# Will this change to a Trainium2 kernel pass its check?

The kernel runs 3 model parts in a row (fastc, vitl, phimoe) on the 8 cores of one Trainium2 chip. It is written with Tile and Bass and kept as a source tree under src/, which a build step joins into one file. The check builds it, runs it in the instruction-level simulator with the race detector on, and compares the outputs with a reference. The source before the change passes.

## The change

~~~diff
--- a/src/fastc/ffn.py
+++ b/src/fastc/ffn.py
@@ -13,7 +13,7 @@
     _, rstd = norm.feature_norm(k, tag, norm.chunks_of(x), bank, k.tile("mean512"), idle, scaled=(h[:, :, 0:n], f["gain"]), between=ready)
     switch(k, SILU)
     return h, rstd
-def run(k, f, h, rstd, per_bank, down=None):
+def run(k, f, h, rstd, per_bank, second):
     nc, n, tag = k.nc, f["n"], f["tag"]
     hid, z, b = (k.tile(f"{s}_{tag}") for s in ("hid", "z", "b"))
     ups, total = k.columns[f["b_up"]], c.HID // 128
@@ -41,23 +41,26 @@
             act = nc.scalar.activation(hid[:, m + i, :], out[:, i, :], ACT.Silu, bias=bias[:, i : i + 1])
         flags.up("feed_hidden", act)
     tiles, early = [hid, z, b, rstd, ups[0]], [h, *(k.tile(f"{f['up'].name}{i}") for i in range(f["up"].pieces))]
-    if down is None:
-        feed.run(groups, products, empty, [], None, tiles, early)
-        return
-    out, sums = down[0], [k.arena.banks(i) for i in down[1]]
-    xh = k.tile("xh")
-    def step(m, j):
-        mm = nc.tensor.matmul(sums[m][:, 0:n], lhsT=f["down"].at(k, j, m * 128, m * 128 + 128), rhs=hid[:, j, :], start=j == 0, stop=j == total - 1)
-        if j == total - 1:
-            flags.up("feed_summed", mm)
-    def finish():
-        for m in range(c.CH):
-            flags.wait(nc.vector, "feed_summed", m + 1)
-            flags.up("feed_out", nc.vector.scalar_tensor_tensor(out[m][:], sums[m][:, 0:n], 0.5, xh[:, m, :], OP.mult, OP.add))
-    order = [(m, j) for j in range(total - TAIL) for m in range(c.CH)] + [(m, j) for m in range(c.CH) for j in range(total - TAIL, total)]
-    steps = [(j // per_bank + 1, lambda m=m, j=j: step(m, j)) for m, j in order]
-    tiles += [out[-1], xh, *sums, *(k.tile(f"{f['down'].name}{i}") for i in range(f["down"].pieces))]
-    feed.run(groups, products, empty, steps, finish, tiles, early, out[:-1])
+    steps, finish, more, outs = second(feed, lambda j: j // per_bank + 1)
+    feed.run(groups, products, empty, steps, finish, [*tiles, *more], early, outs)
+def down(k, f, out, banks):
+    nc, n, total = k.nc, f["n"], c.HID // 128
+    hid, xh, sums = k.tile(f"hid_{f['tag']}"), k.tile("xh"), [k.arena.banks(i) for i in banks]
+    def stage(feed, need):
+        def step(m, j):
+            lhs = f["down"].at(k, j, m * 128, m * 128 + 128)
+            mm = nc.tensor.matmul(sums[m][:, 0:n], lhsT=lhs, rhs=hid[:, j, :], start=j == 0, stop=j == total - 1)
+            if j == total - 1:
+                feed.f.up("feed_summed", mm)
+        def finish():
+            for m in range(c.CH):
+                feed.f.wait(nc.vector, "feed_summed", m + 1)
+                feed.f.up("feed_out", nc.vector.scalar_tensor_tensor(out[m][:], sums[m][:, 0:n], 0.5, xh[:, m, :], OP.mult, OP.add))
+        order = [(m, j) for j in range(total - TAIL) for m in range(c.CH)] + [(m, j) for m in range(c.CH) for j in range(total - TAIL, total)]
+        steps = [(need(j), lambda m=m, j=j: step(m, j)) for m, j in order]
+        tiles = [out[-1], xh, *sums, *(k.tile(f"{f['down'].name}{i}") for i in range(f["down"].pieces))]
+        return steps, finish, tiles, out[:-1]
+    return stage
 def residual(k, x, f):
     half, xh = k.tile("half_b"), k.tile("xh")
     k.nc.vector.tensor_scalar(half[:], k.cols(f["b_down"], c.CH), 0.5, None, OP.mult)
--- a/src/fastc/leave.py
+++ b/src/fastc/leave.py
@@ -13,16 +13,31 @@
 def residual(k, turned):
     for (part, _, n), ps in zip(PARTS, turned):
         k.nc.vector.scalar_tensor_tensor(k.tile(f"res_{part}")[:], k.tile("b_row")[0:n, :], 0.5, ps[0:n, :], OP.mult, OP.add)
-def finish(k, which, hid, ring):
-    nc = k.nc
-    part, at, n = PARTS[which]
+def first(k, bank):
+    nc, hid, res, ps = k.nc, k.tile("hid_f2"), k.tile("res_b"), k.arena.banks(bank)
+    _, at, n = PARTS[0]
+    def stage(feed, need):
+        def step(j):
+            mm = nc.tensor.matmul(ps[0:n, :], lhsT=hid[:, j, at : at + n], rhs=c.W_F2DOWN.at(k, j, 0, c.D), start=j == 0, stop=j == 15)
+            if j == 15:
+                feed.f.up("feed_summed", mm)
+        def finish():
+            feed.f.wait(nc.vector, "feed_summed", 1)
+            feed.f.up("feed_out", nc.vector.scalar_tensor_tensor(res[:], ps[0:n, :], 0.5, res[:], OP.mult, OP.add))
+        weights = [k.tile(f"{c.W_F2DOWN.name}{i}") for i in range(c.W_F2DOWN.pieces)]
+        return [(need(j), lambda j=j: step(j)) for j in range(16)], finish, [res, ps, *weights], ()
+    return stage
+def second(k, ring):
+    _, at, n = PARTS[1]
+    res, ps = k.tile("res_a"), ring.next()
+    held_rows(k, ps[0:n, :], lambda j: k.tile("hid_f2")[:, j, at : at + n], lambda j: c.W_F2DOWN.at(k, j, 0, c.D), 16)
+    k.nc.vector.scalar_tensor_tensor(res[:], ps[0:n, :], 0.5, res[:], OP.mult, OP.add)
+def norm_out(k, which):
+    part, _, n = PARTS[which]
     res, y0 = k.tile(f"res_{part}"), k.tile(f"y0_{part}")
-    ps = ring.next()
-    held_rows(k, ps[0:n, :], lambda j: hid[:, j, at : at + n], lambda j: c.W_F2DOWN.at(k, j, 0, c.D), 16)
-    nc.vector.scalar_tensor_tensor(res[:], ps[0:n, :], 0.5, res[:], OP.mult, OP.add)
     mean, rstd = norm.row_stats(k, f"r{part}", res[:], k.tile("eps5"))
-    nc.vector.scalar_tensor_tensor(res[:], res[:], mean, k.tile("g_out")[0:n, :], OP.subtract, OP.mult)
-    nc.vector.scalar_tensor_tensor(y0[:], res[:], rstd, k.tile("b_out")[0:n, :], OP.mult, OP.add)
+    k.nc.vector.scalar_tensor_tensor(res[:], res[:], mean, k.tile("g_out")[0:n, :], OP.subtract, OP.mult)
+    k.nc.vector.scalar_tensor_tensor(y0[:], res[:], rstd, k.tile("b_out")[0:n, :], OP.mult, OP.add)
 def send(k):
     gather.rows(k, [(k.tile(f"y0_{p}")[:], k.tile(f"y0_all_{p}")) for p in "ba"])
 def store(k):
--- a/src/schedule.py
+++ b/src/schedule.py
@@ -35,8 +35,7 @@
         bufs = consts.plan("start", "p_out") + f_plan.bufs() + v_plan.bufs() + p_plan.bufs()
         k = Ctx(tc, ins, outs, stack, bufs, STAGES)
         with tc.manual_schedule():
-            fastc(k)
-            vitl(k)
+            vitl(k, fastc(k))
             phimoe(k)
 def fastc(k):
     ar = k.arena
@@ -59,7 +58,7 @@
     h = f_ffn.normed(k, k.tile("x0"), f_config.FFN1, high, lambda: turn(k, "early", high), (0, 4, 0))
     f_ffn.residual(k, k.tile("x0"), f_config.FFN1)
     x1 = [k.tile(f"x1_{m}") for m in range(f_config.CH)]
-    f_ffn.run(k, f_config.FFN1, *h, 2, (x1, [4, 5, 6, 7]))
+    f_ffn.run(k, f_config.FFN1, *h, 2, f_ffn.down(k, f_config.FFN1, x1, [4, 5, 6, 7]))
     k.stream.gate(switch(k, LOGS))
     f_load.qkv_weights(k)
     v_load.first(k)
@@ -94,23 +93,27 @@
     ar.enter("f2")
     turned = f_leave.turn(k, k.tile("x3"), Ring(ar, [6, 7]))
     h = f_ffn.normed(k, k.tile("x3"), f_config.FFN2, Ring(ar, [4, 5]), idle=(0, 3, 6))
-    f_ffn.run(k, f_config.FFN2, *h, 3)
+    f_leave.residual(k, turned)
+    v_fold.column(k)
+    f_ffn.run(k, f_config.FFN2, *h, 3, f_leave.first(k, 5))
     switch(k, LOGS)
-    f_leave.residual(k, turned)
     ar.enter("leave")
     k.exchange.open(k.tile("vx_all"), parts=2)
-    f_leave.finish(k, 0, k.tile("hid_f2"), high)
-    v_fold.biases(k, low)
+    f_leave.norm_out(k, 0)
+    biases = v_fold.biases(k, low)
     warm(k, 8, 3)
-def vitl(k):
+    return biases
+def vitl(k, biases):
     ar = k.arena
     low, high, wide = Ring(ar, [0, 1, 2, 3]), Ring(ar, [4, 5, 6, 7]), Ring(ar, [6, 7])
     ar.enter("v_in")
     switch(k, LOGS)
     v_qkv.spread(k, low)
+    biases()
     v_fold.weights(k, range(3, 4))
     v_qkv.constants(k)
-    f_leave.finish(k, 1, k.tile("hid_f2"), low)
+    f_leave.second(k, low)
+    f_leave.norm_out(k, 1)
     f_leave.send(k)
     v_mix.residual(k)
     warm(k, 8, 3)
--- a/src/vitl/fold.py
+++ b/src/vitl/fold.py
@@ -6,12 +6,13 @@
         nc.gpsimd.tensor_scalar(half[:, 0, :], raw[:, c.IN + j, :], k.col("v_g_a", c.IN + j), None, OP.mult)
         nc.gpsimd.tensor_scalar(half[:, 1, :], raw[:, j, :], k.col("v_g_a", j), None, OP.mult)
         nc.gpsimd.tensor_tensor(out[:, j, :], half[:, 0, :], half[:, 1, :], OP.add)
+def column(k):
+    k.nc.vector.tensor_copy(k.tile("vb_col")[:], k.cols("v_b_a", c.CH))
 def biases(k, ring):
     nc, raw, b = k.nc, k.tile("vw_raw"), k.tile("vb_col")
-    nc.vector.tensor_copy(b[:], k.cols("v_b_a", c.CH))
     ps = ring.next()
     for i in range(3):
         for j in range(c.CH):
             nc.tensor.matmul(ps[:, i : i + 1], lhsT=raw[:, j, i * 128 : i * 128 + 128], rhs=b[:, j : j + 1], start=j == 0, stop=j == c.CH - 1)
-    nc.vector.tensor_tensor(k.tile("vb_qkv")[:], ps[:, 0:3], k.cols("v_b_q", 3), OP.add)
+    return lambda: nc.vector.tensor_tensor(k.tile("vb_qkv")[:], ps[:, 0:3], k.cols("v_b_q", 3), OP.add)
 
--- a/src/vitl/plan.py
+++ b/src/vitl/plan.py
@@ -7,8 +7,8 @@
         Buf("vw_raw", [P, c.CH, 384], BF16, "f1", "v_in"),
         Buf("vw_half", [P, 2, 384], F32, "attn", "v_in"),
         Buf("vw_qkv", [P, c.IN, 384], BF16, "attn", "v_attn"),
-        Buf("vb_col", [P, c.CH], BF16, "leave", "leave"),
-        Buf("vb_qkv", [P, 3], F32, "leave", "v_attn"),
+        Buf("vb_col", [P, c.CH], BF16, "f2", "leave"),
+        Buf("vb_qkv", [P, 3], F32, "v_in", "v_attn"),
         Buf("vx_n", [P, c.HALF], BF16, "v_in", "v_in"),
         Buf("vx_own", [P, c.IN, c.OWN], BF16, "v_in", "v_in"),
         Buf("vx_all", [P, 8, c.IN, c.OWN], BF16, "leave", "v_attn"),
~~~

## Review

The diff moves the second feed-forward's output rows of PARTS[0] into the steps and finish that f_ffn.run passes to feed.run, splits v_fold.biases and hands its closure from fastc to vitl across a stage change. Which stages, banks and rings does src/schedule.py set around these calls before the change?

~~~text
$ cat -n src/schedule.py | sed -n '28,107p'
28	from src.vitl import mix as v_mix
29	from src.vitl import mlp as v_mlp
30	from src.vitl import plan as v_plan
31	from src.vitl import qkv as v_qkv
32	STAGES = ["start", "f1", "qkv", "attn", "mix", "conv", "f2", "leave", "v_in", "v_attn", "v_mix", "v_up", "v_down", "v_leave", "p_in", "p_attn", "p_out"]
33	def run(tc, ins, outs):
34	    with ExitStack() as stack:
35	        bufs = consts.plan("start", "p_out") + f_plan.bufs() + v_plan.bufs() + p_plan.bufs()
36	        k = Ctx(tc, ins, outs, stack, bufs, STAGES)
37	        with tc.manual_schedule():
38	            fastc(k)
39	            vitl(k)
40	            phimoe(k)
41	def fastc(k):
42	    ar = k.arena
43	    low, high, one = Ring(ar, [0, 1, 2, 3]), Ring(ar, [4, 5, 6, 7]), Ring(ar, [7])
44	    f_load.first_weights(k)
45	    pid = f_load.window(k)
46	    started = switch(k, LOGS)
47	    f_load.vectors(k, "early", f_config.EARLY, k.nc.sync)
48	    f_rope.load(k, pid)
49	    f_conv.edges(k, pid)
50	    consts.make(k)
51	    f_load.turn_window(k, low)
52	    k.stream.gate(started)
53	    f_load.second_weights(k)
54	    f_load.early_weights(k)
55	    ar.enter("f1")
56	    f_qkv.constants(k)
57	    k.exchange.open(*f_qkv.landing(k))
58	    f_rope.copies(k)
59	    h = f_ffn.normed(k, k.tile("x0"), f_config.FFN1, high, lambda: turn(k, "early", high), (0, 4, 0))
60	    f_ffn.residual(k, k.tile("x0"), f_config.FFN1)
61	    x1 = [k.tile(f"x1_{m}") for m in range(f_config.CH)]
62	    f_ffn.run(k, f_config.FFN1, *h, 2, (x1, [4, 5, 6, 7]))
63	    k.stream.gate(switch(k, LOGS))
64	    f_load.qkv_weights(k)
65	    v_load.first(k)
66	    f_load.vectors(k, "late", f_config.LATE, k.nc.sync)
67	    v_load.vectors(k)
68	    f_load.rows(k)
69	    f_qkv.weights(k)
70	    ar.enter("qkv")
71	    f_rope.turn(k, low)
72	    f_qkv.normed(k, x1, high)
73	    f_qkv.project(k, low, high)
74	    f_qkv.send(k)
75	    turn(k, "late", low)
76	    turn(k, "vitl", low)
77	    warm(k, 4, 3)
78	    ar.enter("attn")
79	    k.stream.gate(f_qkv.place(k))
80	    f_load.late_weights(k)
81	    k.exchange.open(k.tile("mix_got"))
82	    f_conv.diagonals(k)
83	    v_fold.weights(k, range(3))
84	    f_attend.run(k)
85	    ar.enter("mix")
86	    f_mix.send(k)
87	    f_mix.pair(k)
88	    f_mix.project(k, x1, k.tile("x2"), low)
89	    ar.enter("conv")
90	    f_conv.gated(k, k.tile("x2"), high, low)
91	    v_load.second(k)
92	    out = f_conv.taps(k, low)
93	    f_conv.project(k, out, k.tile("x2"), k.tile("x3"), Ring(ar, [4, 5]), high)
94	    ar.enter("f2")
95	    turned = f_leave.turn(k, k.tile("x3"), Ring(ar, [6, 7]))
96	    h = f_ffn.normed(k, k.tile("x3"), f_config.FFN2, Ring(ar, [4, 5]), idle=(0, 3, 6))
97	    f_ffn.run(k, f_config.FFN2, *h, 3)
98	    switch(k, LOGS)
99	    f_leave.residual(k, turned)
100	    ar.enter("leave")
101	    k.exchange.open(k.tile("vx_all"), parts=2)
102	    f_leave.finish(k, 0, k.tile("hid_f2"), high)
103	    v_fold.biases(k, low)
104	    warm(k, 8, 3)
105	def vitl(k):
106	    ar = k.arena
107	    low, high, wide = Ring(ar, [0, 1, 2, 3]), Ring(ar, [4, 5, 6, 7]), Ring(ar, [6, 7])
~~~

Lines 94-104 showed f2 with the turned rows in Ring [6, 7], and biases taking low.next() in stage leave; lines after 107 were not shown. The diff calls f_ffn.run and feed.run: how does src/fastc/ffn.py order products, banks and waits?

~~~text
$ cat -n src/fastc/ffn.py | sed -n '1,70p'
1	from src.common import norm
2	from src.common.feed import Feed
3	from src.common.tables import SILU, switch
4	from src.common.types import ACT, OP
5	from src.fastc import config as c
6	TAIL = 4
7	def normed(k, x, f, bank, between=lambda: None, idle=(0, 4, 6)):
8	    nc, n, tag = k.nc, f["n"], f["tag"]
9	    h = k.tile(f"h_{tag}")
10	    def ready():
11	        between()
12	        nc.vector.tensor_copy(h[:, :, n : n + 1].rearrange("p c o -> p (c o)"), k.cols(f["bias"], c.CH))
13	    _, rstd = norm.feature_norm(k, tag, norm.chunks_of(x), bank, k.tile("mean512"), idle, scaled=(h[:, :, 0:n], f["gain"]), between=ready)
14	    switch(k, SILU)
15	    return h, rstd
16	def run(k, f, h, rstd, per_bank, down=None):
17	    nc, n, tag = k.nc, f["n"], f["tag"]
18	    hid, z, b = (k.tile(f"{s}_{tag}") for s in ("hid", "z", "b"))
19	    ups, total = k.columns[f["b_up"]], c.HID // 128
20	    feed = Feed(k, f"feed_{tag}", [0, 1, 2, 3])
21	    flags = feed.f
22	    span = lambda g: (g * per_bank, min(per_bank, total - g * per_bank))
23	    groups = -(-total // per_bank)
24	    def products(g, bank):
25	        m, count = span(g)
26	        for i in range(count):
27	            for j in range(c.CH):
28	                at = slice(i * (n + 1), (i + 1) * (n + 1))
29	                mm = nc.tensor.matmul(bank[:, at], lhsT=f["up"].at(k, j, (m + i) * 128, (m + i) * 128 + 128), rhs=h[:, j, :], start=j == 0, stop=j == c.CH - 1)
30	        return mm
31	    def empty(g, bank):
32	        m, count = span(g)
33	        ps = bank[:, 0 : count * (n + 1)].rearrange("p (m t) -> p m t", t=n + 1)
34	        bias, out = b[:, m : m + count], z[:, g % 2, 0:count, :]
35	        feed.made(nc.vector, g)
36	        flags.wait(nc.vector, "feed_hidden", g - 1)
37	        nc.vector.tensor_tensor(bias, ps[:, :, n : n + 1].rearrange("p m o -> p (m o)"), ups[0][:, ups[1] + m : ups[1] + m + count], OP.add)
38	        flags.up("feed_read", nc.vector.tensor_tensor(out, ps[:, :, 0:n], rstd[:].unsqueeze(1).to_broadcast([128, count, n]), OP.mult))
39	        flags.wait(nc.scalar, "feed_read", g + 1)
40	        for i in range(count):
41	            act = nc.scalar.activation(hid[:, m + i, :], out[:, i, :], ACT.Silu, bias=bias[:, i : i + 1])
42	        flags.up("feed_hidden", act)
43	    tiles, early = [hid, z, b, rstd, ups[0]], [h, *(k.tile(f"{f['up'].name}{i}") for i in range(f["up"].pieces))]
44	    if down is None:
45	        feed.run(groups, products, empty, [], None, tiles, early)
46	        return
47	    out, sums = down[0], [k.arena.banks(i) for i in down[1]]
48	    xh = k.tile("xh")
49	    def step(m, j):
50	        mm = nc.tensor.matmul(sums[m][:, 0:n], lhsT=f["down"].at(k, j, m * 128, m * 128 + 128), rhs=hid[:, j, :], start=j == 0, stop=j == total - 1)
51	        if j == total - 1:
52	            flags.up("feed_summed", mm)
53	    def finish():
54	        for m in range(c.CH):
55	            flags.wait(nc.vector, "feed_summed", m + 1)
56	            flags.up("feed_out", nc.vector.scalar_tensor_tensor(out[m][:], sums[m][:, 0:n], 0.5, xh[:, m, :], OP.mult, OP.add))
57	    order = [(m, j) for j in range(total - TAIL) for m in range(c.CH)] + [(m, j) for m in range(c.CH) for j in range(total - TAIL, total)]
58	    steps = [(j // per_bank + 1, lambda m=m, j=j: step(m, j)) for m, j in order]
59	    tiles += [out[-1], xh, *sums, *(k.tile(f"{f['down'].name}{i}") for i in range(f["down"].pieces))]
60	    feed.run(groups, products, empty, steps, finish, tiles, early, out[:-1])
61	def residual(k, x, f):
62	    half, xh = k.tile("half_b"), k.tile("xh")
63	    k.nc.vector.tensor_scalar(half[:], k.cols(f["b_down"], c.CH), 0.5, None, OP.mult)
64	    for m in range(c.CH):
65	        k.nc.vector.tensor_scalar(xh[:, m, :], x[:, m, :], half[:, m : m + 1], None, OP.add)
~~~

Those lines showed products on feed banks 0-3, hidden activations on scalar, and steps keyed by j // per_bank + 1; Feed comes from src/common/feed.py, line 2. How does feed.run order steps, finish, releases of tiles and waits on counts?

~~~text
$ cat -n src/common/feed.py | sed -n '1,80p'
1	NAMES = ["feed_" + n for n in ("made", "read", "hidden", "summed", "out")]
2	class Feed:
3	    def __init__(self, k, name, banks, frees="feed_read"):
4	        self.frees = frees
5	        self.k, self.name, self.f, self.banks = k, name, k.flags, [k.arena.banks(b) for b in banks]
6	    def run(self, groups, products, empty, steps, finish, tiles, early, outs=()):
7	        nc, f, done = self.k.nc, self.f, {}
8	        f.enter(NAMES)
9	        with self.k.tc.tile_critical(name=self.name, done=done):
10	            for g in range(groups):
11	                bank = self.banks[g % len(self.banks)]
12	                f.wait(nc.tensor, self.frees, g - len(self.banks) + 1)
13	                f.up("feed_made", products(g, bank))
14	                empty(g, bank)
15	            for need, emit in steps:
16	                f.wait(nc.tensor, "feed_hidden", need)
17	                emit()
18	            if finish:
19	                finish()
20	            f.close(done, {"feed_out" if finish else "feed_hidden": [*tiles, *self.banks], "feed_made": early})
21	            for i, tile in enumerate(outs):
22	                done[(f.sems["feed_out"], i + 1)] = [tile[:]]
23	    def made(self, engine, g):
24	        self.f.wait(engine, "feed_made", g + 1)
~~~

The diff takes banks through k.arena.banks(5) in f_leave.first and changes the planned first stages of vb_col and vb_qkv in src/vitl/plan.py; schedule.py line 42 gives k.arena the name ar. How does src/common/arena.py place tiles, start and end their lives, and build banks?

~~~text
$ cat -n src/common/arena.py | sed -n '1,80p'
1	from typing import NamedTuple
2	from src.common.types import F32, P, PSUM, width_of
3	SBUF_BYTES = 206 * 1024
4	BANK_BYTES = 2048
5	BANKS = 8
6	class Buf(NamedTuple):
7	    name: str
8	    shape: list
9	    dtype: object
10	    first: str
11	    last: str
12	    @property
13	    def nbytes(self):
14	        cells = 1
15	        for n in self.shape[1:]:
16	            cells *= n
17	        return -(-cells * width_of(self.dtype) // 32) * 32
18	def weight_bufs(w, first, last, dtype):
19	    each = lambda s, i: s if isinstance(s, str) else s[i]
20	    return [Buf(f"{w.name}{i}", w.shape(), dtype, each(first, i), each(last, i)) for i in range(w.pieces)]
21	def layout(bufs, stages):
22	    at = {s: i for i, s in enumerate(stages)}
23	    placed, where = [], {}
24	    order = sorted(bufs, key=lambda b: -b.nbytes * (1 + at[b.last] - at[b.first]))
25	    for b in order:
26	        lo, hi = at[b.first], at[b.last]
27	        assert lo <= hi, b
28	        busy = sorted((o, o + n) for o, n, f, l in placed if f <= hi and lo <= l)
29	        off = 0
30	        for start, end in busy:
31	            if off + b.nbytes <= start:
32	                break
33	            off = max(off, end)
34	        assert off + b.nbytes <= SBUF_BYTES, f"no room for {b.name}: {off} + {b.nbytes}"
35	        assert b.name not in where, b.name
36	        placed.append((off, b.nbytes, lo, hi))
37	        where[b.name] = off
38	    return where
39	class Arena:
40	    def __init__(self, tc, stack, bufs, stages):
41	        self.bufs = {b.name: b for b in bufs}
42	        self.where = layout(bufs, stages)
43	        self.sbuf = stack.enter_context(tc.tile_pool(name="arena", bufs=1))
44	        self.psum = stack.enter_context(tc.tile_pool(name="banks", bufs=1, space=PSUM))
45	        self.live, self.order, self.now = {}, list(stages), 0
46	    def enter(self, stage):
47	        assert self.order.index(stage) >= self.now, stage
48	        self.now = self.order.index(stage)
49	    def tile(self, name):
50	        b = self.bufs[name]
51	        span = self.order.index(b.first), self.order.index(b.last)
52	        assert span[0] <= self.now <= span[1], f"{name} used in stage {self.order[self.now]}, planned {b.first} to {b.last}"
53	        if name not in self.live:
54	            self.live[name] = self.sbuf.tile(b.shape, b.dtype, name=name, tag=name, offset=self.where[name])
55	        return self.live[name]
56	    def banks(self, first, count=1, dtype=F32):
57	        cols = count * BANK_BYTES // width_of(dtype)
58	        tag = f"bank{first}x{count}{dtype}"
59	        return self.psum.tile([P, cols], dtype, name=tag.replace(".", "_"), tag=tag, offset=first * BANK_BYTES)
60	class Ring:
61	    def __init__(self, arena, firsts, width=1):
62	        self.arena, self.firsts, self.width, self.turn = arena, list(firsts), width, 0
63	    def next(self, dtype=F32):
64	        first = self.firsts[self.turn % len(self.firsts)]
65	        self.turn += 1
66	        return self.arena.banks(first, self.width, dtype)
~~~

arena.py 56-66 showed a new PSUM tile per banks call, at offset first * BANK_BYTES, and rings advancing per next. The diff defers the vb_qkv read of a ring bank past v_qkv.spread: what banks does src/vitl/qkv.py take there?

~~~text
$ cat -n src/vitl/qkv.py | sed -n '1,60p'
1	from src.common import norm
2	from src.common.types import ACT, BF16, OP
3	from src.vitl import config as c
4	def constants(k):
5	    nc = k.nc
6	    nc.gpsimd.memset(k.tile("v_ext2")[:, :, :, c.HEAD : c.HEAD + 1], 1.0)
7	    for h in range(2):
8	        nc.gpsimd.memset(k.tile(f"v_q{h}")[c.HEAD :, :], 0.0)
9	        nc.gpsimd.memset(k.tile(f"v_k{h}")[c.HEAD :, :], 0.0)
10	        nc.gpsimd.memset(k.tile(f"v_k{h}")[c.HEAD : c.HEAD + 1, :], 1.0)
11	def spread(k, ring):
12	    nc, xn, own, al = k.nc, k.tile("vx_n"), k.tile("vx_own"), k.tile("vx_all")
13	    y0 = k.tile("y0_b")
14	    norm.row_apply(k, xn[:], y0[:], norm.row_stats(k, "v0", y0[:], k.tile("eps5")))
15	    ps = ring.next(BF16)
16	    for j in range(c.IN):
17	        nc.tensor.transpose(ps[:, j * 128 : j * 128 + 128], xn[:, j * 128 : j * 128 + 128], k.tile("eye")[:])
18	    nc.vector.tensor_copy(own[:].rearrange("p c t -> p (c t)"), ps[:, 0:512])
19	    for at in (slice(0, 2), slice(2, 4)):
20	        k.exchange.send([(al[:, :, at, :], own[:, at, :])], acquire=[al[:, :, at, :]], repeat="R p c t -> S p R c t")
21	def project(k, ring):
22	    nc, al, w = k.nc, k.tile("vx_all"), k.tile("vw_qkv")
23	    bias = k.tile("vb_qkv")
24	    jobs = [(half, i, name, ring.next()) for half in range(2) for i, name in enumerate("qk")]
25	    for part in (range(0, 2), range(2, c.IN)):
26	        for half, i, name, ps in jobs:
27	            for j in part:
28	                out = ps[:].rearrange("p (r t) -> p r t", t=c.OWN)
29	                mm = nc.tensor.matmul(out, lhsT=w[:, j, i * 128 : i * 128 + 128], rhs=al[:, half * 4 : half * 4 + 4, j, :], start=j == 0, stop=j == c.IN - 1)
30	    k.stream.gate(mm)
31	    for half, i, name, ps in jobs:
32	        tokens = slice(half * 512, half * 512 + 512)
33	        nc.scalar.activation(k.tile(f"v_{name}0")[0 : c.HEAD, tokens], ps[0 : c.HEAD, :], ACT.Identity, bias=bias[0 : c.HEAD, i : i + 1])
34	        nc.vector.tensor_scalar(k.tile(f"v_{name}1")[0 : c.HEAD, tokens], ps[c.HEAD :, :], bias[c.HEAD :, i : i + 1], None, OP.add)
35	def values(k):
36	    nc, al, w, v = k.nc, k.tile("vx_all"), k.tile("vw_qkv"), k.tile("v_ext2")
37	    def make(bank, half):
38	        for r in range(4):
39	            for j in range(c.IN):
40	                mm = nc.tensor.matmul(bank[:, r * 128 : r * 128 + 128], lhsT=al[:, half * 4 + r, j, :], rhs=w[:, j, 256:], start=j == 0, stop=j == c.IN - 1)
41	        return mm
42	    def put(bank, half):
43	        return nc.scalar.copy(v[:, half * 4 : half * 4 + 4, :, 0 : c.HEAD], bank[:].rearrange("p (r h d) -> p r h d", r=4, h=2))
44	    return [(lambda bank, half=half: make(bank, half), lambda bank, half=half: put(bank, half)) for half in range(2)]
~~~

Which call sites over src/ advance a ring by next or take a bank by banks, so that the number of turns of fastc's low before v_fold.biases can be counted? Schedule.py line 43 creates that ring; whether vb_qkv's bank meets spread depends on it.

~~~text
$ grep -rnE '\.next\(|arena\.banks\(|ar\.banks\(|def warm|def turn' src
src/vitl/mix.py:17:        ps = ring.next()
src/vitl/mix.py:30:        ps = ring.next(BF16)
src/vitl/mlp.py:14:    sums = [k.arena.banks(b) for b in (6, 7)]
src/vitl/fold.py:12:    ps = ring.next()
src/vitl/qkv.py:15:    ps = ring.next(BF16)
src/vitl/qkv.py:24:    jobs = [(half, i, name, ring.next()) for half in range(2) for i, name in enumerate("qk")]
src/common/params.py:21:def turn(k, group, bank):
src/common/params.py:24:    ps = bank.next(BF16)
src/common/norm.py:16:    ps = bank.next()
src/common/norm.py:36:    ps = bank.next()
src/common/norm.py:59:    ps = ring.next()
src/common/warm.py:1:def warm(k, count, bank):
src/common/warm.py:2:    zero, ps = k.tile("zero"), k.arena.banks(bank)
src/common/arena.py:66:        return self.arena.banks(first, self.width, dtype)
src/common/feed.py:5:        self.k, self.name, self.f, self.banks = k, name, k.flags, [k.arena.banks(b) for b in banks]
src/common/attention.py:16:        self.slots = [k.arena.banks(b, 1) for b in range(4)] if many else [k.arena.banks(b, 2) for b in (0, 2)]
src/common/attention.py:17:        self.t_ring, self.o, self.r = [k.arena.banks(b) for b in (4, 5)], k.arena.banks(6), k.arena.banks(7)
src/common/attention.py:69:    def turned(self, u):
src/common/attention.py:158:    def turn(self, g):
src/common/exchange.py:12:    def turn_over(self, pairs, pattern, **how):
src/phimoe/leave.py:7:        ps = ring.next()
src/phimoe/leave.py:13:        ps = ring.next()
src/phimoe/leave.py:21:    ps = ring.next()
src/phimoe/prepare.py:7:        ps = ring.next(BF16)
src/phimoe/attend.py:5:    ps = ring.next()
src/phimoe/attend.py:11:    rows = ring.next()
src/phimoe/attend.py:29:    ps = ring.next(BF16)
src/phimoe/attend.py:35:    ps = ring.next()
src/phimoe/qkv.py:7:    ps = ring.next()
src/phimoe/qkv.py:19:    ps = ring.next()
src/phimoe/qkv.py:25:    turned = ring.next()
src/phimoe/qkv.py:32:    ps = ring.next()
src/fastc/mix.py:18:        ps = ring.next()
src/fastc/rope.py:20:def turn(k, ring):
src/fastc/rope.py:22:    ps = ring.next(BF16)
src/fastc/leave.py:6:def turn(k, x, ring):
src/fastc/leave.py:9:        out.append(ring.next())
src/fastc/leave.py:20:    ps = ring.next()
src/fastc/conv.py:33:            ps = ring.next()
src/fastc/conv.py:52:        ps = ring.next()
(48 lines in all)
~~~

qkv.py 15 showed spread taking next of vitl's fresh low, bank 0, and warm.py 2 takes bank 3 right after biases, so a deferred read of vb_qkv's bank is open if fastc's low stands at 0 or 3 modulo 4. Other hazards: bank 5, feed counts, vb_col placement. Where does src/fastc/qkv.py advance that ring?

~~~text
$ grep -rnE 'ring|\.next|bank|^def |^    for |^        for |\blow\b|\bhigh\b|\bps = ' src/fastc/qkv.py
7:def constants(k):
14:def weights(k):
15:    for at, w in ((0, c.W_Q), (c.HEAD, c.W_K)):
18:def landing(k):
20:def normed(k, x, bank):
22:    cen, rstd = norm.feature_norm(k, "a", [t[:] for t in x], bank, k.tile("mean512"))
23:    for at, src, n in ((0, c.HALO, c.A), (c.A, c.WIN_A + c.HALO, c.B)):
26:    for i in range(c.CH):
28:def project(k, ring, ring_v):
33:        ps = cut(ring.next(), hi - lo)
34:        for h in range(lo, hi):
36:        for h in range(lo, hi):
45:        ps = cut(ring.next(), n)
51:        ps = cut(ring_v.next(), hi - lo)
52:        for i in range(lo, hi):
68:def send(k):
71:def place(k):
73:    for x, name in ((1, "k_aug"), (0, "q_aug")):
74:        for part, first, n in PARTS:
81:def turn_values(k):
83:    def make(bank):
84:        for b in range(10):
86:            out = bank[:, 0:320].bitcast(BF16)[:, b * c.HEAD : b * c.HEAD + c.HEAD]
89:    def put(bank):
90:        return k.nc.scalar.copy(v[:, :, 0 : c.HEAD], bank[:, 0:320].bitcast(BF16).rearrange("p (b d) -> p b d", d=c.HEAD))
~~~

The grep listed conv.py lines 33 and 52 with a next each but was cut at 40 of 48 lines. How many turns do gated and taps, given low by schedule.py lines 90 and 92, take from that ring?

~~~text
$ cat -n src/fastc/conv.py | sed -n '12,80p'
12	    row = table[bass.ds(pid, 1), :].rearrange("o e -> (o e)").partition_broadcast(128)
13	    k.stream.load([k.tile("edge")], [(k.tile("edge")[:], row)], k.nc.scalar)
14	def diagonals(k):
15	    diag, eye = k.tile("tap_diag"), k.tile("eye")
16	    for i in range(c.TAPS * c.CH):
17	        k.nc.gpsimd.tensor_scalar(diag[:, i, :], eye[:], k.col("taps", i), 0.5, OP.mult, OP.mult)
18	def gated(k, x, bank, ring):
19	    nc, h, glu, n = k.nc, k.tile("h_c"), k.tile("glu"), c.WIN
20	    half, gate, value, both = k.tile("half_b"), k.tile("gate"), k.tile("value"), k.tile("b_glu")
21	    folded = []
22	    fold = lambda: folded.append(norm.fold_bias(k, both, c.W_PW1, "b_c", "b_pw1", ring))
23	    _, rstd = norm.feature_norm(k, "c", norm.chunks_of(x), bank, k.tile("mean512"), (0, 1, 0), scaled=(h, "g_c"), between=fold)
24	    switch(k, SILU)
25	    folded[0]()
26	    nc.vector.tensor_scalar(half[:], both[:, c.CH :], 0.5, None, OP.mult)
27	    edge, e = k.tile("edge"), c.HALO
28	    def mask(m):
29	        for i, at in ((0, 0), (1, n - e)):
30	            nc.vector.tensor_scalar(glu[:, m, at : at + e], glu[:, m, at : at + e], edge[:, i : i + 1], None, OP.mult)
31	    for m in range(c.CH + 1):
32	        if m < c.CH:
33	            ps = ring.next()
34	            a, g = ps[:, 0:n], ps[:, n : 2 * n]
35	            held_weights(k, g, c.W_PW1, lambda j: h[:, j, :], c.D + m * 128, c.D + m * 128 + 128)
36	            held_weights(k, a, c.W_PW1, lambda j: h[:, j, :], m * 128, m * 128 + 128)
37	            t, v = gate[:, m % 2, :], value[:, m % 2, :]
38	            nc.vector.tensor_tensor(t, g, rstd[:], OP.mult)
39	            nc.scalar.activation(t, t, ACT.Tanh, scale=0.5, bias=half[:, m : m + 1])
40	            nc.vector.tensor_tensor(v, a, rstd[:], OP.mult)
41	            nc.scalar.activation(v, v, ACT.Identity, bias=both[:, m : m + 1])
42	        if m:
43	            out = glu[:, m - 1, :]
44	            nc.vector.scalar_tensor_tensor(out, gate[:, (m - 1) % 2, :], 1.0, value[:, (m - 1) % 2, :], OP.add, OP.mult)
45	            if m > 1:
46	                mask(m - 2)
47	    mask(c.CH - 1)
48	    switch(k, LOGS)
49	def taps(k, ring):
50	    nc, diag, glu, out = k.nc, k.tile("tap_diag"), k.tile("glu"), []
51	    for m in range(c.CH):
52	        ps = ring.next()
53	        for j in range(c.TAPS):
54	            nc.tensor.matmul(ps[:, 0 : c.OUT], lhsT=diag[:, j * c.CH + m, :], rhs=glu[:, m, j : j + c.OUT], start=j == 0, stop=j == c.TAPS - 1)
55	        out.append(ps[:, 0 : c.OUT])
56	    return out
57	def project(k, conv, x, out, bank, ring):
58	    nc, act, u = k.nc, k.tile("act"), k.tile("conv")
59	    cen, rstd = norm.feature_norm(k, "dw", conv, bank, k.tile("mean512"), idle_bank=6)
60	    switch(k, SILU)
61	    for m in range(c.CH):
62	        nc.vector.tensor_tensor(u[:, m, :], cen[:, m, :], rstd[:], OP.mult)
63	        nc.scalar.activation(act[:, m, :], u[:, m, :], ACT.Silu, scale=k.col("g_dw", m), bias=k.col("b_dw", m))
64	    switch(k, LOGS)
65	    for m in range(c.CH):
66	        ps = ring.next()
67	        held_weights(k, ps[:, 0 : c.OUT], c.W_PW2, lambda j: act[:, j, :], m * 128, m * 128 + 128)
68	        nc.vector.scalar_tensor_tensor(out[:, m, :], ps[:, 0 : c.OUT], k.col("b_pw2", m), x[:, m, c.HALO : c.HALO + c.OUT], OP.add, OP.add)
~~~

The list was cut off before src/fastc/load.py, and mix.py 18 appeared without its loop. What do the window load, the rope turn, the mix projection and the leave code over src/fastc show on rings, with CH and PARTS?

~~~text
$ grep -rnE 'ring\b|\.next\(|^CH =|^CH,|^PARTS|range\(.*CH\)|^IN =|^HID|Buf\("(res|y0|vb|hid)|^W_F2DOWN' src/fastc
src/fastc/mix.py:15:def project(k, x, out, ring):
src/fastc/mix.py:17:    for m in range(c.CH):
src/fastc/mix.py:18:        ps = ring.next()
src/fastc/config.py:3:CH = D // 128
src/fastc/config.py:22:W_F2DOWN = Weight("w_f2down", "fastc_w_f2down", HID, D, "rows", 4)
src/fastc/rope.py:20:def turn(k, ring):
src/fastc/rope.py:22:    ps = ring.next(BF16)
src/fastc/plan.py:11:        *(Buf(f"x1_{m}", [P, c.WIN], F32, "f1", "mix") for m in range(c.CH)),
src/fastc/plan.py:19:        Buf("hid_f1", [P, c.HID // P, c.WIN], BF16, "f1", "f1"),
src/fastc/plan.py:47:        Buf("hid_f2", [P, c.HID // P, c.OUT], BF16, "f2", "v_in"),
src/fastc/plan.py:53:        Buf("res_b", [P, c.D], F32, "f2", "leave"),
src/fastc/plan.py:54:        Buf("res_a", [c.A, c.D], F32, "f2", "v_in"),
src/fastc/plan.py:55:        Buf("y0_b", [P, c.D], BF16, "leave", "v_mix"),
src/fastc/plan.py:56:        Buf("y0_a", [c.A, c.D], BF16, "leave", "v_mix"),
src/fastc/plan.py:57:        Buf("y0_all_b", [P, 8, c.D], BF16, "leave", "v_mix"),
src/fastc/plan.py:58:        Buf("y0_all_a", [c.A, 8, c.D], BF16, "leave", "v_mix"),
src/fastc/leave.py:5:PARTS = (("b", c.B0, c.B), ("a", 0, c.A))
src/fastc/leave.py:6:def turn(k, x, ring):
src/fastc/leave.py:9:        out.append(ring.next())
src/fastc/leave.py:10:        for m in range(c.CH):
src/fastc/leave.py:16:def finish(k, which, hid, ring):
src/fastc/leave.py:20:    ps = ring.next()
src/fastc/conv.py:16:    for i in range(c.TAPS * c.CH):
src/fastc/conv.py:18:def gated(k, x, bank, ring):
src/fastc/conv.py:22:    fold = lambda: folded.append(norm.fold_bias(k, both, c.W_PW1, "b_c", "b_pw1", ring))
src/fastc/conv.py:33:            ps = ring.next()
src/fastc/conv.py:49:def taps(k, ring):
src/fastc/conv.py:51:    for m in range(c.CH):
src/fastc/conv.py:52:        ps = ring.next()
src/fastc/conv.py:57:def project(k, conv, x, out, bank, ring):
src/fastc/conv.py:61:    for m in range(c.CH):
src/fastc/conv.py:65:    for m in range(c.CH):
src/fastc/conv.py:66:        ps = ring.next()
src/fastc/ffn.py:12:        nc.vector.tensor_copy(h[:, :, n : n + 1].rearrange("p c o -> p (c o)"), k.cols(f["bias"], c.CH))
src/fastc/ffn.py:27:            for j in range(c.CH):
src/fastc/ffn.py:54:        for m in range(c.CH):
src/fastc/ffn.py:57:    order = [(m, j) for j in range(total - TAIL) for m in range(c.CH)] + [(m, j) for m in range(c.CH) for j in range(total - TAIL, total)]
src/fastc/ffn.py:64:    for m in range(c.CH):
src/fastc/load.py:33:def turn_window(k, ring):
src/fastc/load.py:37:        ps = ring.next(BF16)
(47 lines in all)
~~~

conv.py 33 and 52, mix.py 18, rope.py 22 and params.py 24 showed their turns, while qkv.py 33 and 45 in src/fastc advance the first ring in code whose repetition was not shown. How many turns does f_qkv.project take from low, and what ranges bound its loops?

~~~text
$ cat -n src/fastc/qkv.py | sed -n '1,68p'
1	from src.common import norm
2	from src.common.project import held_rows
3	from src.common.types import ACT, BF16, OP, P
4	from src.fastc import config as c
5	GROUPS = ((0, 3), (3, 6), (6, 8))
6	PARTS = (("b", c.A, c.B), ("a", 0, c.A))
7	def constants(k):
8	    nc, q_aug, k_aug = k.nc, k.tile("q_aug"), k.tile("k_aug")
9	    nc.gpsimd.memset(q_aug[c.HEAD :, :], 0.0)
10	    nc.gpsimd.memset(k_aug[c.HEAD :, :], 0.0)
11	    nc.gpsimd.memset(k_aug[c.HEAD : c.HEAD + 1, :], 1.0)
12	    nc.gpsimd.memset(k.tile("v_ext")[:, :, c.HEAD : c.HEAD + 1], 1.0)
13	    nc.gpsimd.memset(k.tile("mix_nat")[:], 0.0)
14	def weights(k):
15	    for at, w in ((0, c.W_Q), (c.HEAD, c.W_K)):
16	        src = k.tile(f"{w.name}0")[:].rearrange("p c (h d) -> p c h d", d=c.HEAD)
17	        k.nc.gpsimd.tensor_copy(k.tile("w_qk")[:, :, :, at : at + c.HEAD], src)
18	def landing(k):
19	    return [k.tile("qkv_got")]
20	def normed(k, x, bank):
21	    nc, own = k.nc, k.tile("h_own")
22	    cen, rstd = norm.feature_norm(k, "a", [t[:] for t in x], bank, k.tile("mean512"))
23	    for at, src, n in ((0, c.HALO, c.A), (c.A, c.WIN_A + c.HALO, c.B)):
24	        r = rstd[:, src : src + n].unsqueeze(1).to_broadcast([P, c.CH, n])
25	        nc.vector.tensor_tensor(own[:, :, at : at + n], cen[:, :, src : src + n], r, OP.mult)
26	    for i in range(c.CH):
27	        nc.vector.tensor_scalar(own[:, i, :], own[:, i, :], k.col("g_a", i), k.col("b_a", i), OP.mult, OP.add)
28	def project(k, ring, ring_v):
29	    nc, own, w, table = k.nc, k.tile("h_own"), k.tile("w_qk"), k.tile("cos_t")
30	    qk, qc, qs, out = (k.tile(n) for n in ("qk", "qk_c", "qk_s", "qkv_own"))
31	    cut = lambda ps, n: ps[:, 0 : n * c.OWN].rearrange("p (r t) -> p r t", t=c.OWN)
32	    def products(lo, hi):
33	        ps = cut(ring.next(), hi - lo)
34	        for h in range(lo, hi):
35	            held_rows(k, ps[:, h - lo, :], lambda j: w[:, j, h, :], lambda j: own[:, j, :], c.CH)
36	        for h in range(lo, hi):
37	            nc.scalar.activation(qk[:, h, :], ps[:, h - lo, :], ACT.Identity, bias=k.col("b_qk", h))
38	    def rotate(lo, hi, slot):
39	        n = hi - lo
40	        wide = lambda i: table[:, i, :].unsqueeze(1).to_broadcast([P, n, c.OWN])
41	        nc.vector.tensor_tensor(qc[:, slot, 0:n, :], qk[:, lo:hi, :], wide(0), OP.mult)
42	        nc.vector.tensor_tensor(qs[:, slot, 0:n, :], qk[:, lo:hi, :], wide(1), OP.mult)
43	    def total(lo, hi, slot):
44	        n = hi - lo
45	        ps = cut(ring.next(), n)
46	        nc.tensor.matmul(ps, lhsT=k.tile("eye")[:], rhs=qc[:, slot, 0:n, :], start=True, stop=False)
47	        nc.tensor.matmul(ps, lhsT=k.tile("swap")[:], rhs=qs[:, slot, 0:n, :], start=False, stop=True)
48	        nc.vector.tensor_copy(out[:, lo:hi, 0, :], ps[0 : c.HEAD])
49	        nc.scalar.copy(out[:, lo:hi, 1, :], ps[c.HEAD :])
50	    def values(lo, hi):
51	        ps = cut(ring_v.next(), hi - lo)
52	        for i in range(lo, hi):
53	            held_rows(k, ps[:, i - lo, :], lambda j: c.W_V.at(k, j, i * 128, i * 128 + 128), lambda j: own[:, j, :], c.CH)
54	        heads = out[:].rearrange("p (i two) s t -> p two i s t", two=2)
55	        nc.vector.tensor_copy(heads[:, 0, lo:hi, 2, :], ps[0 : c.HEAD])
56	        nc.scalar.copy(heads[:, 1, lo:hi, 2, :], ps[c.HEAD :])
57	    products(*GROUPS[0])
58	    products(*GROUPS[1])
59	    rotate(*GROUPS[0], 0)
60	    total(*GROUPS[0], 0)
61	    products(*GROUPS[2])
62	    rotate(*GROUPS[1], 1)
63	    values(0, 3)
64	    total(*GROUPS[1], 1)
65	    rotate(*GROUPS[2], 0)
66	    values(3, 4)
67	    total(*GROUPS[2], 0)
68	def send(k):
~~~

The grep showed src/fastc/load.py 33-37 with turn_window taking next inside a loop whose header was not printed; schedule.py line 51 gives it low. How many turns does that loop take before stage f1?

~~~text
$ cat -n src/fastc/load.py | sed -n '1,60p'
1	from concourse import bass
2	from src.common import params
3	from src.common.types import BF16
4	from src.fastc import config as c
5	def window(k):
6	    x, tok, pid = k.src("fastc_x"), k.tile("x_tok"), k.nc.scalar.partition_id()
7	    b = pid * c.B + (c.FIRST_B - c.HALO)
8	    low = k.nc.s_assert_within(pid * c.A - ((pid + 7) // 8) * c.HALO, 0, c.TOKENS - c.HALO)
9	    high = k.nc.s_assert_within(pid * c.B + (c.FIRST_B + c.B) - (pid // 7) * c.HALO, 0, c.TOKENS - c.HALO)
10	    rows = [(0, 84, 1, b + 48), (40, 48, 0, b), (4, 36, 0, pid * c.A), (0, 4, 0, low), (84, 4, 1, high)]
11	    k.stream.load([tok], [(tok[p : p + n, j, :], x[bass.ds(at, n), :]) for p, n, j, at in rows], k.nc.scalar)
12	    return pid
13	def vectors(k, group, names, engine):
14	    get = lambda n: [(0, 0, params.whole(k.src(f"fastc_{n}")))]
15	    row = lambda n, col: (0, col, k.src(f"fastc_{n}").rearrange("(h d) -> h d", d=c.HEAD))
16	    special = {"b_qk": [row("b_q", 0), row("b_k", c.HEAD)], "b_v": [row("b_v", 0), row("b_v", c.HEAD)], "taps": [(0, 0, k.src("fastc_taps").rearrange("j (c p) -> (j c) p", p=128))]}
17	    params.load(k, group, names, {n: special[n] if n in special else get(n) for n, _ in names}, engine)
18	def rows(k):
19	    for tile, name in (("b_row", "b_f2down"), ("g_out", "g_out"), ("b_out", "b_out")):
20	        k.stream.load([k.tile(tile)], [(k.tile(tile)[:], k.src(f"fastc_{name}").partition_broadcast(128))])
21	def first_weights(k):
22	    c.W_F1UP.load(k, range(2))
23	def second_weights(k):
24	    c.W_F1UP.load(k, range(2, 4))
25	def early_weights(k):
26	    c.W_F1DOWN.load(k)
27	def qkv_weights(k):
28	    for weight in (c.W_Q, c.W_K, c.W_V):
29	        weight.load(k)
30	def late_weights(k):
31	    for weight in (c.W_O, c.W_PW1, c.W_PW2, c.W_F2UP, c.W_F2DOWN):
32	        weight.load(k)
33	def turn_window(k, ring):
34	    nc, tok, x0 = k.nc, k.tile("x_tok"), k.tile("x0")
35	    n = c.HALF
36	    for j in range(2):
37	        ps = ring.next(BF16)
38	        for i in range(c.CH):
39	            nc.tensor.transpose(ps[:, i * n : i * n + n], tok[:, j, i * 128 : i * 128 + 128], k.tile("eye")[0:n, 0:n])
40	        nc.vector.tensor_copy(x0[:, :, j * n : j * n + n], ps[:, 0 : c.CH * n].rearrange("p (c n) -> p c n", n=n))
~~~

load.py 36-37 gives two turns and qkv.py 57-67 six. With rope 1, params 2, mix CH, gated 1 + CH, taps CH, that is 12 + 3 CH, or 24 for CH likely 4: bank 0, as in spread. From arena.py 59, what does the library say of a slot reallocated while its old tile is still to be read?

~~~text
$ grep -rnE '[Dd]eadlock|(already|been|was|after|is) (been )?releas|use.after|old tile|overlapping tile|[Rr]elease.*(overlap|last (read|use))' lib/concourse
(library or docs, not printed)
~~~

The grep did not state the rule for a late read; it pointed to lib/concourse/tile_scheduler.py 119-146, where slot waits, when there are any, are added to the text of the deadlock exception. Unread: the flags code, the shifted SBUF layout, the CH value, the bodies of norm.py 59, rope.py 22 and params.py 24. What does the check give for bank 0, held by biases and requested by spread?

## Verdict

1. The change makes v_fold.biases return its PSUM read as a closure. The old fold.py read ps into vb_qkv at once in stage leave. Now vitl calls biases() after v_qkv.spread.
2. Bank of that ps: fastc's low (schedule.py 43) advances by turn_window 2 (load.py 36-37), rope.turn 1 (rope.py 22), f_qkv.project 6 (qkv.py 57-67), params.turn 2 (schedule.py 75-76), mix CH (mix.py 17-18), gated 1 + CH (conv.py 22, 33), taps CH (conv.py 51-52). Sum 12 + 3 CH; with CH likely 4 it is 24, modulo 4 is 0: bank 0.
3. spread calls next on vitl's fresh low (schedule.py 107, qkv.py 15): also bank 0, a new tile at the same offset (arena.py 56-66). Its slot needs the old ps released, but the last read of ps comes later, behind the vector copy of qkv.py 18, which needs the transposes into that slot. This is a cycle and weighs most; likely a slot-wait deadlock, a bad read being the alternative.
4. warm on bank 3 does not meet bank 0.
5. Feed: steps need j // 3 + 1 hidden groups, at most 6, and six groups raise it (ffn.py 23, 42); finish follows (feed.py 15-19). Counter resets in the flags code stay open, judged a lesser risk.
6. Bank 5 is a new tile after the norm ring; release by its readers is likely. vb_col's longer life shifts the layout, but arena.py 28-33 separates overlapping lives.

Forecast: deadlock.

## The check

~~~text
tile_stack_fastc_vitl_phimoe.py: 44 modules, 1719 lines
E   concourse.bass_interp.DeadlockException: Deadlock detected!
E   Tile vw_down0_2102 (needed by I-3922, InstRemoteWaitInc from src/common/stream.py:16) is waiting for a slot of tag 'vw_down0' (without tag= or offset=, a tile's tag is its name) of pool 'arena' (bufs=1); live tiles on the bytes of that tag's free slots: w_f2down1_848, w_f2down2_853.
E   Tile bank0x1dt_bfloat16_2001 (needed by I-2002, InstMatmult from src/vitl/qkv.py:17) is waiting for a slot of tag 'bank0x1dt.bfloat16' of pool 'banks' (bufs=1); live tiles on the bytes of that tag's free slots: bank0x1dt_float32_1958.
E   If tiles on the same bytes must be live at the same time, give one of them other bytes, for example with offset= or a larger ring window.
Core 0 deadlocked waiting for tile slot vw_down0_2102 (space=SB, bytes=1048576, tag=Some("vw_down0_arena_95")) in I-3922
Core 0 deadlocked waiting for tile slot bank0x1dt_bfloat16_2001 (space=PSUM, bytes=262144, tag=Some("bank0x1dt.bfloat16_banks_98")) in I-2002
(cores stuck: [0]; every core's waits and its program are in check.log)
1 failed
~~~

## Finding the cause

The check answered with a deadlock: the bfloat16 tile on bank 0, needed by qkv.py 17, waits behind bank0x1dt_float32_1958. Schedule.py line 43 also builds a ring named one over bank 7. Where does the changed src/schedule.py use one, low, high and biases?

~~~text
$ grep -rnE '\bone\b|biases|spread|\bhigh\b|Ring\(|warm\(|f_leave|ar\.enter' src/schedule.py
12:from src.fastc import leave as f_leave
42:    low, high, one = Ring(ar, [0, 1, 2, 3]), Ring(ar, [4, 5, 6, 7]), Ring(ar, [7])
54:    ar.enter("f1")
58:    h = f_ffn.normed(k, k.tile("x0"), f_config.FFN1, high, lambda: turn(k, "early", high), (0, 4, 0))
69:    ar.enter("qkv")
71:    f_qkv.normed(k, x1, high)
72:    f_qkv.project(k, low, high)
76:    warm(k, 4, 3)
77:    ar.enter("attn")
84:    ar.enter("mix")
88:    ar.enter("conv")
89:    f_conv.gated(k, k.tile("x2"), high, low)
92:    f_conv.project(k, out, k.tile("x2"), k.tile("x3"), Ring(ar, [4, 5]), high)
93:    ar.enter("f2")
94:    turned = f_leave.turn(k, k.tile("x3"), Ring(ar, [6, 7]))
95:    h = f_ffn.normed(k, k.tile("x3"), f_config.FFN2, Ring(ar, [4, 5]), idle=(0, 3, 6))
96:    f_leave.residual(k, turned)
98:    f_ffn.run(k, f_config.FFN2, *h, 3, f_leave.first(k, 5))
100:    ar.enter("leave")
102:    f_leave.norm_out(k, 0)
103:    biases = v_fold.biases(k, low)
104:    warm(k, 8, 3)
105:    return biases
106:def vitl(k, biases):
108:    low, high, wide = Ring(ar, [0, 1, 2, 3]), Ring(ar, [4, 5, 6, 7]), Ring(ar, [6, 7])
109:    ar.enter("v_in")
111:    v_qkv.spread(k, low)
112:    biases()
115:    f_leave.second(k, low)
116:    f_leave.norm_out(k, 1)
117:    f_leave.send(k)
119:    warm(k, 8, 3)
120:    v_qkv.project(k, high)
121:    ar.enter("v_attn")
124:    f_leave.store(k)
127:    ar.enter("v_mix")
129:    warm(k, 5, 3)
130:    v_mix.project(k, high)
131:    warm(k, 8, 3)
132:    v_mix.normed(k, high)
(52 lines in all)
~~~

feed.py lines 8 and 12-20 showed f.enter, f.wait and f.close on k.flags, whose counter handling stayed unread before the check. Where over src/ are enter, close, up and wait of those flags defined?

~~~text
$ grep -rnE 'class Flags|def (enter|close|up|wait)\(|k?\.?flags = |Feed\(' src
src/vitl/mlp.py:12:    feed = Feed(k, "mlp", [0, 1, 2, 3], frees="feed_hidden")
src/common/flags.py:1:class Flags:
src/common/flags.py:4:    def enter(self, names):
src/common/flags.py:9:    def up(self, name, inst):
src/common/flags.py:13:    def wait(self, engine, name, count):
src/common/flags.py:18:    def close(self, done, finished):
src/common/arena.py:46:    def enter(self, stage):
src/fastc/conv.py:9:    flags = np.ones((8, 2), np.float32)
src/fastc/ffn.py:20:    feed = Feed(k, f"feed_{tag}", [0, 1, 2, 3])
src/fastc/ffn.py:21:    flags = feed.f
~~~

The printed check output listed two slot waits, the one of vw_down0 naming w_f2down1 and w_f2down2 as live. Which instructions does check.log show as waiting around bank 0, vb_qkv and the w_f2down tiles?

~~~text
$ grep -rnE 'bank0x1dt|w_f2down[12]_|vb_qkv|fold\.py|bank7x1' check.log
24:Core 0, ins I-2012, InstTensorTensor from src/vitl/fold.py:17 deadlocked waiting for instruction I-2006, InstTensorCopy from src/vitl/qkv.py:18 to start in instruction I-2012
25:Core 0, ins I-2013, InstTensorScalarPtr from src/vitl/fold.py:6 deadlocked waiting for instruction I-2010, InstRemoteWaitInc from src/common/exchange.py:24 to start in instruction I-2013
26:Core 0, ins I-2014, InstTensorScalarPtr from src/vitl/fold.py:7 deadlocked waiting for instruction I-2013, InstTensorScalarPtr from src/vitl/fold.py:6 to start in instruction I-2014
27:Core 0, ins I-2015, InstTensorTensor from src/vitl/fold.py:8 deadlocked waiting for instruction I-2013, InstTensorScalarPtr from src/vitl/fold.py:6 to complete in instruction I-2015
28:Core 0, ins I-2015, InstTensorTensor from src/vitl/fold.py:8 deadlocked waiting for instruction I-2014, InstTensorScalarPtr from src/vitl/fold.py:7 to complete in instruction I-2015
29:Core 0, ins I-2017, InstMemset from src/vitl/qkv.py:6 deadlocked waiting for instruction I-2015, InstTensorTensor from src/vitl/fold.py:8 to start in instruction I-2017
53:Core 0, ins I-2045, InstTensorScalarPtr from src/fastc/leave.py:34 deadlocked waiting for instruction I-2012, InstTensorTensor from src/vitl/fold.py:17 to start in instruction I-2045
116:Core 0, ins I-2087, InstMatmult from src/vitl/qkv.py:29 deadlocked waiting for instruction I-2015, InstTensorTensor from src/vitl/fold.py:8 to complete in instruction I-2087
124:Core 0, ins I-2089, InstMatmult from src/vitl/qkv.py:29 deadlocked waiting for instruction I-2015, InstTensorTensor from src/vitl/fold.py:8 to complete in instruction I-2089
132:Core 0, ins I-2091, InstMatmult from src/vitl/qkv.py:29 deadlocked waiting for instruction I-2015, InstTensorTensor from src/vitl/fold.py:8 to complete in instruction I-2091
140:Core 0, ins I-2093, InstMatmult from src/vitl/qkv.py:29 deadlocked waiting for instruction I-2015, InstTensorTensor from src/vitl/fold.py:8 to complete in instruction I-2093
142:Core 0, ins I-2094, InstActivation from src/vitl/qkv.py:33 deadlocked waiting for instruction I-2012, InstTensorTensor from src/vitl/fold.py:17 to complete in instruction I-2094
145:Core 0, ins I-2095, InstTensorScalarPtr from src/vitl/qkv.py:34 deadlocked waiting for instruction I-2012, InstTensorTensor from src/vitl/fold.py:17 to complete in instruction I-2095
149:Core 0, ins I-2096, InstActivation from src/vitl/qkv.py:33 deadlocked waiting for instruction I-2012, InstTensorTensor from src/vitl/fold.py:17 to complete in instruction I-2096
152:Core 0, ins I-2097, InstTensorScalarPtr from src/vitl/qkv.py:34 deadlocked waiting for instruction I-2012, InstTensorTensor from src/vitl/fold.py:17 to complete in instruction I-2097
157:Core 0, ins I-2098, InstActivation from src/vitl/qkv.py:33 deadlocked waiting for instruction I-2012, InstTensorTensor from src/vitl/fold.py:17 to complete in instruction I-2098
[cut]
~~~

check.log 24 has the read of fold.py 17 waiting for the copy of qkv.py 18 to start, flags live in src/common/flags.py, and line 42 is where the listed lines name the ring one. Does a build with the bias sums on that ring's bank 7 schedule, run and pass?

The message names bank0x1dt_bfloat16_2001, needed by the transpose of src/vitl/qkv.py:17, which waits for a slot while bank0x1dt_float32_1958 is live. That live tile is the ps of v_fold.biases, taken from fastc's low (schedule.py:103), whose 24 earlier turns bring it to bank 0 again; spread takes the first turn of vitl's low, bank 0 too. The read of ps (fold.py:17) now sits in the closure called at schedule.py:112, after spread, and check.log line 24 shows it waiting for the vector copy of qkv.py:18 to start. The copy needs the transposes, the transposes need the slot, and the slot needs that read. The changed return line in fold.py, together with the late call, set it off. The wait of vw_down0 on w_f2down1 and w_f2down2 is likely a consequence.

~~~diff
--- a/src/schedule.py
+++ b/src/schedule.py
@@ -100,7 +100,7 @@
     ar.enter("leave")
     k.exchange.open(k.tile("vx_all"), parts=2)
     f_leave.norm_out(k, 0)
-    biases = v_fold.biases(k, low)
+    biases = v_fold.biases(k, one)
     warm(k, 8, 3)
     return biases
 def vitl(k, biases):
~~~

The bias sums lie on bank 7, which neither warm on bank 3 nor spread on bank 0 requests before the closure reads them, so both slot waits should vanish. The kernel likely passes, with the late read kept; the counter handling in flags.py was not read, so a fault in the feed stays possible.

~~~text
tile_stack_fastc_vitl_phimoe.py: 44 modules, 1719 lines
Relative error of output 0 in the simulator: 3.855e-03
Relative error of output 1 in the simulator: 4.753e-03
Relative error of output 2 in the simulator: 5.989e-03
1 passed
~~~

## Why

The change defers the read of the bias sums' PSUM tile (src/vitl/fold.py:17) into a closure called after v_qkv.spread. In src/schedule.py, fastc's low gave that tile bank 0, and spread requested bank 0 as well (src/vitl/qkv.py:15). The transposes of qkv.py:17 waited for a slot while the bias tile was live; check.log line 24 shows the deferred read waiting for the copy of qkv.py:18 to start, and that copy reads what the transposes write. Tile's scheduler stopped at this cycle during the build. With only the bias sums moved to bank 7, the late read stayed and the check passed, so the wait of vw_down0 did not recur either.

For the bias sums, reading bank 0 before spread requested it held, reading it after that request deadlocked, and reading late from bank 7 held.

Read before the verdict: src/schedule.py:28-107, src/fastc/ffn.py:1-70, src/common/feed.py:1-80, src/common/arena.py:1-80, src/vitl/qkv.py:1-60, src/fastc/conv.py:12-80, src/fastc/qkv.py:1-68, src/fastc/load.py:1-60.
